# Will this change to a Trainium2 kernel pass its check?

The kernel runs 3 model parts in a row (gemma270, modernb, openelm) on the 8 cores of one Trainium2 chip. It is written with Tile and Bass and kept as a source tree under src/, which a build step joins into one file. The check builds it, runs it in the instruction-level simulator with the race detector on, and compares the outputs with a reference. The source before the change passes.

## The change

~~~diff
--- a/src/common/norms.py
+++ b/src/common/norms.py
@@ -25,9 +25,9 @@
     core.warm.fill(last, gap)
     return rstd(core, sums, n, eps)
 def rms_scale(core, out, x, gains, sums, n, eps, gap=1200):
-    shape = x.shape[1:]
+    shape = list(x.shape[1:])
     z = core.tmp("work_a", [P, *shape], F32)
     core.nc.vector.tensor_tensor(z[:], x[:], gains, ALU.mult)
     r = rms(core, sums, x[:], shape, n, eps, gap)
-    core.nc.vector.tensor_tensor(out[:], z[:], r[:].unsqueeze(1).to_broadcast([P, *shape]), ALU.mult)
+    core.nc.vector.tensor_tensor(out, z[:], r[:].unsqueeze(1).to_broadcast([P, *shape]), ALU.mult)
 
--- a/src/gemma270/qkv.py
+++ b/src/gemma270/qkv.py
@@ -19,7 +19,7 @@
     x, h, k, v = (core.tile(t + g.tag) for t in ("g.x", s + "h", s + "k", s + "v"))
     all_keys, all_vals = core.tile(s + "keys" + g.tag), core.tile(s + "vals" + g.tag)
     with as_written(core, "PE"):
-        norms.rms_scale(core, h, x, core.gain_block(G_A + 5 * i, DIM_TILES, n), core.arena.bank(g.sum_bank, [n])[:, 0:n], DIM, EPS, gap)
+        norms.rms_scale(core, h[:], x, core.gain_block(G_A + 5 * i, DIM_TILES, n), core.arena.bank(g.sum_bank, [n])[:, 0:n], DIM, EPS, gap)
         ps = view(core.arena.bank(KEY_BANK, [2 * n]), 2, n)
         for e in range(2):
             project(core, ps[:, e, :], w[s + "w_k"], cols(e), h, DIM_TILES)
--- a/src/modernb/attend.py
+++ b/src/modernb/attend.py
@@ -22,9 +22,10 @@
         if a >= len(self.score_banks):
             pe.wait_ge(self.sem["exp"], a - len(self.score_banks) + 1)
         out = self.score_banks[a % len(self.score_banks)][:, 0:512]
-        pick = core.tile("m.keys")[:, :, a, :].rearrange("p r (j i) -> p j r i", i=16)
-        pe.matmul(out, core.tile("m.q")[:, a].rearrange("p s n -> p (s n)"), pick, start=True, stop=False)
-        pe.matmul(out, core.tile("ident")[:], core.tile("m.mask")[:], start=False, stop=True).then_inc(self.sem["scores"], 1)
+        for part in range(2):
+            pick = core.tile(f"m.keys{part}")[:, :, a, :].rearrange("p r (j i) -> p j r i", i=16)
+            pe.matmul(out[:, cols(part, 256)], core.tile("m.q")[:, a].rearrange("p s n -> p (s n)"), pick, start=part == 0, stop=False, skip_group_check=True)
+        pe.matmul(out, core.tile("ident")[:], core.tile("m.mask")[:], start=False, stop=True, skip_group_check=True).then_inc(self.sem["scores"], 1)
     def top(self, a):
         v = self.core.nc.vector
         v.wait_ge(self.sem["scores"], a + 1)
@@ -66,7 +67,7 @@
             pe.wait_ge(self.sem["act_out"], a - 1)
             pe.wait_ge(self.sem["dve_out"], a - 1)
         for j in range(KEY_TILES):
-            done = pe.matmul(self.mix_banks[a % 2][:, 0:P], self.core.tile("m.vals")[:, j, cols(a)], self.pt[a % 2][:, j, :], start=j == 0, stop=j == KEY_TILES - 1)
+            done = pe.matmul(self.mix_banks[a % 2][:, 0:P], self.core.tile(f"m.vals{j // 2}")[:, j % 2, cols(a)], self.pt[a % 2][:, j, :], start=j == 0, stop=j == KEY_TILES - 1)
         done.then_inc(self.sem["mixed"], 1)
     def out(self, a, half):
         nc, rows = self.core.nc, slice(64 * half, 64 * half + 64)
@@ -75,7 +76,7 @@
         op(self.core.tile("m.mix")[rows, a, :], self.mix_banks[a % 2][rows, rows]).then_inc(self.sem[sem], 1)
     def run(self):
         core, sem = self.core, self.sem
-        tiles = [core.tile(t) for t in ("m.q", "m.keys", "m.mask", "m.vals", "m.mix", "ident")]
+        tiles = [core.tile(t) for t in ("m.q", "m.keys0", "m.keys1", "m.mask", "m.vals0", "m.vals1", "m.mix", "ident")]
         done = {(sem[k], PAIRS // 2 if k.endswith("copy") else PAIRS): [] for k in SIGNALS}
         work = [*self.score_banks, *self.turn_banks, *self.mix_banks, *self.p, *self.pt, self.tops, self.totals, self.invs]
         done[(sem["act_out"], PAIRS)] = done[(sem["dve_out"], PAIRS)] = tiles + work
--- a/src/modernb/config.py
+++ b/src/modernb/config.py
@@ -1,4 +1,5 @@
 TOKENS = 64
+HALF = 32
 DIM = 768
 DIM_TILES = 6
 PAIRS = 6
--- a/src/modernb/norm.py
+++ b/src/modernb/norm.py
@@ -1,14 +1,13 @@
 from src.common import norms
-from src.common.hw import ACT, ALU, F32, P
-from src.modernb.config import DIM, DIM_TILES, EPS, TOKENS
-def layer_norm(core, out, x, xb, first_gain, banks):
-    nc = core.nc
-    shape = [P, DIM_TILES, TOKENS]
-    spread = lambda row: row.unsqueeze(1).to_broadcast(shape)
-    sums = core.arena.bank(banks[0], [TOKENS])[:, 0:TOKENS]
-    core.warm.fill(norms.column_sums(core, sums, xb, DIM_TILES), 1600)
+from src.common.hw import ALU, F32, P
+from src.modernb.config import DIM, DIM_TILES, EPS
+def layer_norm(core, out, x, xb, first_gain, banks, gap=1600):
+    n = x.shape[2]
+    shape = [P, DIM_TILES, n]
+    sums = core.arena.bank(banks[0], [n])[:, 0:n]
+    core.warm.fill(norms.column_sums(core, sums, xb, DIM_TILES), gap)
     c = core.tmp("work_b", shape, F32)
-    nc.vector.scalar_tensor_tensor(c[:], spread(sums), -1.0 / DIM, x[:], ALU.mult, ALU.add)
-    sums = core.arena.bank(banks[1], [TOKENS])[:, 0:TOKENS]
-    norms.rms_scale(core, out, c, core.gain_block(first_gain, DIM_TILES, TOKENS), sums, DIM, EPS, 1600)
+    core.nc.vector.scalar_tensor_tensor(c[:], sums.unsqueeze(1).to_broadcast(shape), -1.0 / DIM, x, ALU.mult, ALU.add)
+    sums = core.arena.bank(banks[1], [n])[:, 0:n]
+    norms.rms_scale(core, out, c, core.gain_block(first_gain, DIM_TILES, n), sums, DIM, EPS, gap)
 
--- a/src/modernb/plan.py
+++ b/src/modernb/plan.py
@@ -1,10 +1,10 @@
 from src.common.arena import Buf
 from src.common.hw import BF16, F32, I32
 from src.common.stream import rows_of
-from src.modernb.config import DIM_TILES, HIDDEN_TILES, TOKENS
+from src.modernb.config import DIM_TILES, HALF, HIDDEN_TILES, TOKENS
 def buffers():
     n = TOKENS
-    return [
+    b = [
         Buf("m.turn_rows", [2, 4, 32], BF16, "late", "late", parts=n),
         Buf("m.turn_raw", [2, 32], BF16, "load", "late", parts=n),
         Buf("m.cos", [n], F32, "late", "m.qkv"),
@@ -15,18 +15,23 @@
         Buf("m.x", [DIM_TILES, n], BF16, "g1.postA", "m.out"),
         Buf("m.x1", [DIM_TILES, n], F32, "m.out", "m.ffn"),
         Buf("m.xb", [DIM_TILES, n], BF16, "m.out", "m.out"),
-        Buf("m.h", [DIM_TILES, n], BF16, "m.qkv", "m.qkv"),
-        Buf("m.k", [DIM_TILES, n], BF16, "m.qkv", "m.att"),
-        Buf("m.v", [768], BF16, "m.qkv", "m.att", parts=n),
-        Buf("m.q", [DIM_TILES, 2, n], BF16, "m.qkv", "m.att"),
-        Buf("m.keys", [8, DIM_TILES, n], BF16, "g1.ffnB", "m.att"),
-        Buf("m.vals", [4, 768], BF16, "g1.ffnB", "m.att"),
+        Buf("m.h", [DIM_TILES, n], BF16, "late", "m.qkv"),
+        Buf("m.q", [DIM_TILES, 2, n], BF16, "late", "m.att"),
         Buf("m.mix", [DIM_TILES, n], BF16, "m.att", "m.out"),
         Buf("m.h2", [DIM_TILES, n], BF16, "m.out", "m.ffn"),
         Buf("m.hid", [HIDDEN_TILES, n], BF16, "m.ffn", "m.ffn"),
         Buf("m.y", [DIM_TILES, n], BF16, "m.ffn", "end"),
         Buf("m.y_rows", [768], BF16, "m.ffn", "end", parts=n),
     ]
+    for part in range(2):
+        first = "m.qkv" if part else "late"
+        b += [
+            Buf(f"m.k{part}", [DIM_TILES, HALF], BF16, first, "m.att"),
+            Buf(f"m.v{part}", [768], BF16, first, "m.att", parts=HALF),
+            Buf(f"m.keys{part}", [8, DIM_TILES, HALF], BF16, "late", "m.att"),
+            Buf(f"m.vals{part}", [2, 768], BF16, "late", "m.att"),
+        ]
+    return b
 def weights(ins):
     w = lambda name: ins[f"modernb_{name}"][:, :]
     return [
--- a/src/modernb/project.py
+++ b/src/modernb/project.py
@@ -11,5 +11,5 @@
     core.warm.fill(last, 1200)
     nc.vector.tensor_tensor(x1[:], x[:], ps, ALU.add)
     nc.scalar.copy(xb[:], x1[:])
-    layer_norm(core, core.tile("m.h2"), x1, xb, G_M, (1, 2))
+    layer_norm(core, core.tile("m.h2")[:], x1[:], xb[:], G_M, (1, 2))
 
--- a/src/modernb/qkv.py
+++ b/src/modernb/qkv.py
@@ -3,50 +3,53 @@
 from src.common.hw import ACT, ALU, BF16, F32, P
 from src.common.matmul import chain, cols, project
 from src.common.order import as_written
-from src.modernb.config import DIM_TILES, G_A, TOKENS
+from src.modernb.config import DIM_TILES, G_A, HALF, TOKENS
 from src.modernb.norm import layer_norm
+def cut_of(part):
+    return slice(part * HALF, (part + 1) * HALF)
+def exchange(core):
+    return Exchange(core, [core.tile(f"m.{t}{part}") for part in range(2) for t in ("keys", "vals")], 4)
 def take(core, g):
     last = min(g.first + g.size, 2 * TOKENS)
     src = core.tile("g.x" + g.tag)[:, :, 0 : last - g.first].rearrange("p k (i s) -> p k i s", s=2)[:, :, :, 1]
     dst = core.tile("m.x")[:, :, g.first // 2 : last // 2]
     core.nc.vector.tensor_copy(dst[:, 0:5, :], src)
     core.nc.vector.tensor_copy(dst[:, 5, :], src[:, 0, :])
-def turned(core, bank, weight, h, scale):
+def turned(core, banks, weight, h, part, scale):
     nc = core.nc
-    shape = [P, DIM_TILES, TOKENS]
-    ps = view(core.arena.bank(bank, [384]), DIM_TILES, TOKENS)
+    shape = [P, DIM_TILES, HALF]
+    ps = view(core.arena.bank(banks[0], [DIM_TILES * HALF]), DIM_TILES, HALF)
     for o in range(DIM_TILES):
         project(core, ps[:, o, :], weight, cols(o), h, DIM_TILES)
     x = core.tmp("m_raw", shape, BF16)
     nc.scalar.activation(x[:], ps, ACT.Copy, scale=scale)
     a, b = core.tmp("work_a", shape, F32), core.tmp("work_b", shape, F32)
-    spread = lambda t: core.tile(t)[:].unsqueeze(1).to_broadcast(shape)
+    spread = lambda t: core.tile(t)[:, cut_of(part)].unsqueeze(1).to_broadcast(shape)
     nc.vector.tensor_tensor(a[:], x[:], spread("m.cos"), ALU.mult)
-    ps2 = view(core.arena.bank(bank + 1, [384]), DIM_TILES, TOKENS)
-    done = nc.tensor.matmul(ps2.rearrange("p k n -> p (k n)"), core.tile("turn")[:], x[:].rearrange("p k n -> p (k n)"), start=True, stop=True)
+    ps2 = view(core.arena.bank(banks[1], [DIM_TILES * HALF]), DIM_TILES, HALF)
+    flat = lambda t: t.rearrange("p k n -> p (k n)")
+    done = nc.tensor.matmul(flat(ps2), core.tile("turn")[:], flat(x[:]), start=True, stop=True)
     nc.vector.tensor_tensor(b[:], ps2, spread("m.sin"), ALU.mult)
     return a, b, done
-def qkv(core):
+def keys_values(core, part, ex, banks, gap):
     nc, w = core.nc, core.stream
-    h, k, v, q = core.tile("m.h"), core.tile("m.k"), core.tile("m.v"), core.tile("m.q")
-    keys, vals = core.tile("m.keys"), core.tile("m.vals")
-    ex = Exchange(core, [keys, vals], 2)
-    nc.gpsimd.memset(q[:], 0.0)
+    x, h = (core.tile(t)[:, :, cut_of(part)] for t in ("m.x", "m.h"))
+    k, v, keys, vals = (core.tile(f"m.{t}{part}") for t in ("k", "v", "keys", "vals"))
     with as_written(core, "PE"):
-        layer_norm(core, h, core.tile("m.x"), core.tile("m.x"), G_A, (6, 5))
-        a, b, _ = turned(core, 0, w["m.w_k"], h, 1.0)
+        layer_norm(core, h, x, x, G_A, banks[0:2], gap)
+        a, b, _ = turned(core, banks[1:3], w["m.w_k"], h, part, 1.0)
         nc.vector.tensor_tensor(k[:], a[:], b[:], ALU.add)
-        flat = lambda t: t.rearrange("p r k n -> p r (k n)")
-        ex.gather(flat(keys[:]), k[:].rearrange("p k n -> p (k n)"), "R p f -> S p R f", keys)
-        ps = core.arena.bank(2, [1024])
+        ex.gather(keys[:].rearrange("p r k n -> p r (k n)"), k[:].rearrange("p k n -> p (k n)"), "R p f -> S p R f", keys)
         for half in range(2):
-            chain(core, ps[0:TOKENS, 512 * half : 512 * half + 384], [(h[:, d, :], w["m.w_v"][:, d, 384 * half : 384 * half + 384]) for d in range(DIM_TILES)])
-            nc.scalar.copy(v[:, 384 * half : 384 * half + 384], ps[0:TOKENS, 512 * half : 512 * half + 384])
+            ps, out = core.arena.bank(banks[half], [384]), slice(384 * half, 384 * half + 384)
+            chain(core, ps[0:HALF, 0:384], [(h[:, d, :], w["m.w_v"][:, d, out]) for d in range(DIM_TILES)])
+            nc.scalar.copy(v[:, out], ps[0:HALF, 0:384])
         ex.gather(vals[:], v[:], "R (j i) e -> S (R i) j e", vals, i=16)
-        a, b, matmul = turned(core, 4, w["m.w_q"], h, 0.125)
-        for half in range(2):
-            rows = slice(64 * half, 64 * half + 64)
-            done = nc.vector.tensor_tensor(q[rows, :, half, :], a[rows], b[rows], ALU.add)
-    ex.close()
+def queries(core, part, banks):
+    with as_written(core, "PE"):
+        a, b, matmul = turned(core, banks, core.stream["m.w_q"], core.tile("m.h")[:, :, cut_of(part)], part, 0.125)
+    for head in range(2):
+        rows = slice(64 * head, 64 * head + 64)
+        done = core.nc.vector.tensor_tensor(core.tile("m.q")[rows, :, head, cut_of(part)], a[rows], b[rows], ALU.add)
     return matmul, done
 
--- a/src/schedule.py
+++ b/src/schedule.py
@@ -108,11 +108,15 @@
     with behind(core, *ffn.end):
         g_attend.attend(core, 1, B)
         ffn.add(warm=False)
+        m_qkv.take(core, A)
         g_project.project_out(core, 1, B)
-        m_qkv.take(core, A)
         late_tables(core)
     core.stream.release("g1.w_o")
-    ffn = Ffn(core, 1, B)
+    core.nc.gpsimd.memset(core.tile("m.q")[:], 0.0)
+    core.ex = m_qkv.exchange(core)
+    m_qkv.keys_values(core, 0, core.ex, (3, 3, 3), gap=0)
+    _, done = m_qkv.queries(core, 0, (3, 3))
+    ffn = Ffn(core, 1, B, [done])
     core.stream.release(*g_plan.gated_weights(1))
     with behind(core, *ffn.end):
         ffn.add()
@@ -126,13 +130,15 @@
     gemma(core)
     weights = o_plan.weights(core.ins)
     core.stream.queue(weights[:3])
-    last = m_qkv.qkv(core)
+    m_qkv.keys_values(core, 1, core.ex, (6, 5, 4), gap=1600)
+    core.ex.close()
+    last = m_qkv.queries(core, 1, (6, 5))
     core.stream.release("m.w_k", "m.w_v", "m.w_q")
     with behind(core, *last):
         for n in range(5):
             o_cache.key_columns(core, n)
     core.stream.release("o.k_past")
-    core.stream.hold(core.tile("m.keys"), core.tile("m.vals"))
+    core.stream.hold(core.tile("m.keys1"), core.tile("m.vals1"))
     core.stream.queue([*o_plan.cache(core)[1:], *weights[3:]])
     m_attend.attend(core)
     for g in (A, B):
~~~

## Review

The diff moves half of the modernb key, value and query work ahead of the last gemma Ffn in src/schedule.py and passes bank 3 three times to keys_values. What surrounds the two schedule hunks: which phases are open, what is released or queued there, and what runs between the early half and the second half?

~~~text
$ cat -n src/schedule.py | sed -n '80,158p'
80	    second_layer(core, first_layer(core))
81	def first_layer(core):
82	    g_attend.attend(core, 0, A)
83	    g_project.project_out(core, 0, A)
84	    ffn = Ffn(core, 0, A)
85	    with behind(core, *ffn.end):
86	        g_attend.attend(core, 0, B)
87	    ffn.add(warm=False)
88	    core.ex = g_qkv.exchange(core, 1)
89	    g_qkv.tables(core, 1)
90	    g_qkv.keys_values(core, 1, A, core.ex, gap=0)
91	    g_project.project_out(core, 0, B)
92	    core.stream.release("g0.w_o")
93	    _, turned = g_qkv.queries(core, 1, A)
94	    ffn = Ffn(core, 0, B, [turned])
95	    core.stream.release(*g_plan.gated_weights(0))
96	    return ffn
97	def second_layer(core, before):
98	    with behind(core, *before.end):
99	        before.add(warm=False)
100	        g_attend.attend(core, 1, A)
101	    g_qkv.keys_values(core, 1, B, core.ex, gap=0)
102	    core.ex.close()
103	    g_project.project_out(core, 1, A, warm=False)
104	    core.stream.hold(core.tile("g1.keysB"), core.tile("g1.valsB"))
105	    _, turned = g_qkv.queries(core, 1, B)
106	    core.stream.release("g1.w_k", "g1.w_v", "g1.w_q")
107	    ffn = Ffn(core, 1, A, [turned])
108	    with behind(core, *ffn.end):
109	        g_attend.attend(core, 1, B)
110	        ffn.add(warm=False)
111	        g_project.project_out(core, 1, B)
112	        m_qkv.take(core, A)
113	        late_tables(core)
114	    core.stream.release("g1.w_o")
115	    ffn = Ffn(core, 1, B)
116	    core.stream.release(*g_plan.gated_weights(1))
117	    with behind(core, *ffn.end):
118	        ffn.add()
119	        m_qkv.take(core, B)
120	def run(tc, stack, ins, outs):
121	    arena = Arena(tc, stack, buffers(), STAGES)
122	    scratch = stack.enter_context(tc.sbuf_pool(name="scratch", bufs=2))
123	    core = core_module.Core(tc, ins, outs, arena, scratch)
124	    core.stream = Stream(core)
125	    begin(core)
126	    gemma(core)
127	    weights = o_plan.weights(core.ins)
128	    core.stream.queue(weights[:3])
129	    last = m_qkv.qkv(core)
130	    core.stream.release("m.w_k", "m.w_v", "m.w_q")
131	    with behind(core, *last):
132	        for n in range(5):
133	            o_cache.key_columns(core, n)
134	    core.stream.release("o.k_past")
135	    core.stream.hold(core.tile("m.keys"), core.tile("m.vals"))
136	    core.stream.queue([*o_plan.cache(core)[1:], *weights[3:]])
137	    m_attend.attend(core)
138	    for g in (A, B):
139	        g_output.finish(core, g)
140	        g_output.send(core, g, (0, 1))
141	    m_project.project_out(core)
142	    core.stream.release("m.w_o")
143	    m_ffn.ffn(core)
144	    core.stream.release("m.w_gate", "m.w_up", "m.w_down")
145	    o_cache.value_rows(core)
146	    core.stream.release("o.v_past")
147	    o_qkv.take(core)
148	    o_qkv.qkv(core)
149	    m_output.send(core)
150	    core.nc.gpsimd.memset(core.tile("o.q")[:], 0.0)
151	    o_qkv.place(core)
152	    o_attend.attend(core)
153	    o_project.project_out(core)
154	    o_ffn.ffn(core)
155	    o_output.finish(core)
~~~

Those lines place m_qkv.take(core, A) before the new keys_values of part 0, and m_qkv.take(core, B) after it; take writes m.x columns from g.first // 2 on. Which columns does group A fill, where are A and B defined, and which banks and stage lists are named beside them?

~~~text
$ grep -rnE '^(A|B|STAGES|[A-Z_]+_BANKS?|[A-Z_]+) *=|Group\(|class Group|sum_bank|"late"|arena\.bank\(' src/gemma270
src/gemma270/config.py:1:LAYERS = 2
src/gemma270/config.py:2:DIM_TILES = 5
src/gemma270/config.py:3:DIM = 640
src/gemma270/config.py:4:HEADS = 4
src/gemma270/config.py:5:HEAD = 256
src/gemma270/config.py:6:HIDDEN_TILES = 16
src/gemma270/config.py:7:EPS = 1e-6
src/gemma270/config.py:8:TOKENS = 160
src/gemma270/config.py:9:class Group:
src/gemma270/config.py:18:        self.out_bank, self.sum_bank, self.query_banks = banks["out"], banks["sums"], banks["queries"]
src/gemma270/config.py:19:A = Group("A", 0, 64, 4, scores=(4, 5), turn=(0, 1), mix=6, out=3, sums=3, queries=(6,))
src/gemma270/config.py:20:B = Group("B", 64, 96, 2, scores=(4, 5, 6, 7), turn=(0, 1), mix=2, out=2, sums=1, queries=(6, 2))
src/gemma270/config.py:21:GROUPS = (A, B)
src/gemma270/config.py:22:HIDDEN_BANKS = (0, 1, 7)
src/gemma270/output.py:12:        ps = view(core.arena.bank(banks[s], [640], BF16), DIM_TILES, 128)
src/gemma270/project.py:8:    bank = core.arena.bank(g.out_bank, [DIM_TILES * n])
src/gemma270/project.py:9:    own = g.sum_bank == g.out_bank
src/gemma270/project.py:14:    sums = core.arena.bank(g.sum_bank, [n])[:, 0:n] if sums is None else sums
src/gemma270/project.py:32:    sums = core.arena.bank(g.sum_bank, [n])[:, 0:n]
src/gemma270/plan.py:5:STAGES = ["g0.preA", "g0.preB", "g0.attA", "g0.outA", "g0.ffnA", "g0.attB", "g0.postA", "g1.preA", "g0.outB", "g0.ffnB"]
src/gemma270/attend.py:7:BANK_KEYS = 512
src/gemma270/attend.py:21:        ps = core.arena.bank(g.score_banks[core.scores % len(g.score_banks)], [size])
src/gemma270/attend.py:35:        ps = view(core.arena.bank(g.turn_banks[core.turns % 2], [512], BF16), 4, P)
src/gemma270/attend.py:41:    ps = view(core.arena.bank(g.mix_bank, [256]), 2, P)
src/gemma270/load.py:14:        got = view(core.arena.bank(half, [480], BF16), 2 * len(tiles), 80)
src/gemma270/load.py:25:        got = view(core.arena.bank(2 + j, [160], BF16), 2, 80)
src/gemma270/qkv.py:22:        norms.rms_scale(core, h, x, core.gain_block(G_A + 5 * i, DIM_TILES, n), core.arena.bank(g.sum_bank, [n])[:, 0:n], DIM, EPS, gap)
src/gemma270/qkv.py:23:        ps = view(core.arena.bank(KEY_BANK, [2 * n]), 2, n)
src/gemma270/qkv.py:26:        ps_v = core.arena.bank(VALUE_BANK, [256])
src/gemma270/qkv.py:28:        sums = core.arena.bank(g.sum_bank, [n])[:, 0:n]
src/gemma270/qkv.py:42:        ps = core.arena.bank(g.query_banks[j], [heads * 2 * n])[:, 0 : heads * 2 * n].rearrange("p (h e n) -> p h e n", h=heads, e=2)
src/gemma270/qkv.py:55:    sums = core.arena.bank(g.sum_bank, [g.blocks])
~~~

Group A starts at 0 with 64 tokens, so take fills m.x columns 0 to 31, the half that part 0 reads; HIDDEN_BANKS is (0, 1, 7). At lines 94 and 107 schedule.py hands the second result of g_qkv.queries to Ffn. The new m_qkv.exchange(core) passes Exchange four destinations and a last argument of 4: what does Exchange do with its semaphores and last argument?

~~~text
$ cat -n src/common/exchange.py | sed -n '1,60p'
1	from contextlib import ExitStack
2	from src.common.hw import ALL_CORES
3	class Exchange:
4	    def __init__(self, core, outs, sems):
5	        self.stack = ExitStack()
6	        self.cc = self.stack.enter_context(core.tc.collective(replica_groups=ALL_CORES, shared_outs=[o[:] for o in outs], sems=sems))
7	        self.slot = 0
8	    def gather(self, dst, src, pattern, whole, **sizes):
9	        sem = self.cc.sems[self.slot]
10	        self.slot += 1
11	        inc = self.cc.remote_dma_broadcast_einops(dst, src, remote_sem=sem, repeat=pattern, sizes=sizes or None)
12	        self.cc.wait_inc(sem, inc, acquire=[whole[:]])
13	        return self.cc.last_trigger
14	    def close(self):
15	        self.stack.close()
~~~

Exchange takes one semaphore per gather, so four gathers meet four semaphores, opens a collective over the outs and keeps it open until close. Does the collective in lib/ limit the semaphores or the number of destinations?

~~~text
$ grep -rnE 'def collective|def remote_dma_broadcast_einops|def wait_inc|shared_outs|last_trigger|class .*Collective|acquire=' lib/concourse
(library or docs, not printed)
~~~

The collective's body and any limit on semaphores or outs stay open. The diff now hands [done] from m_qkv.queries to Ffn in src/schedule.py and runs bank 3 right before it. How does Ffn, in the gated code it builds on, use its last argument, and which banks does it hold?

~~~text
$ cat -n src/common/gated.py | sed -n '1,60p'
1	from src.common.hw import ALU, BF16, F32, P
2	from src.common.order import after
3	LAG = 2
4	class Step:
5	    def __init__(self, tiles, projections, weights, downs, down_weights):
6	        self.tiles, self.projections, self.weights, self.downs, self.down_weights = tiles, projections, weights, downs, down_weights
7	    def groups(self):
8	        sizes = [m for _, m in self.tiles]
9	        cuts = [i for i in range(len(sizes)) if i == 0 or sizes[i] != sizes[i - 1]] + [len(sizes)]
10	        return [(slice(a, b), sizes[a]) for a, b in zip(cuts, cuts[1:])]
11	class Gated:
12	    def __init__(self, core):
13	        self.core = core
14	        self.full, self.scaled, self.active, self.hidden, self.down = (core.tc.alloc_semaphore(f"gated_{k}") for k in ("full", "scaled", "active", "hidden", "down"))
15	    def run(self, name, steps, n, banks, hid, func, uses, r=None, behind=()):
16	        core, nc = self.core, self.core.nc
17	        most = max(len(s.tiles) for s in steps)
18	        ring = [core.arena.bank(b, [most * 2 * n]) for b in banks]
19	        acts = [core.tmp("act", [P, most, n], BF16) for _ in range(2)]
20	        gates = [core.tmp("gate", [P, most, n], F32) for _ in range(2)] if r is not None else []
21	        done = {(self.full, len(steps)): [], (self.active, len(steps)): []}
22	        if gates:
23	            done[(self.scaled, len(steps))] = []
24	        with core.tc.tile_critical(name=name, done=done) as section:
25	            core.act.enter(section, func)
26	            views = [[self.view(ring[t % len(ring)], s, n, j) for j in range(2)] for t, s in enumerate(steps)]
27	            self.project(steps, views, len(ring), done)
28	            self.activate(steps, views, gates, acts, func, r is not None)
29	            self.multiply(steps, views, gates, acts, hid, r)
30	            done[(self.hidden, len(steps))] = [*ring, *acts, *gates]
31	            done.setdefault((self.down, len(steps)), []).extend([hid, *uses])
32	        after(core, section, *behind)
33	        anchors = [nc.tensor.nop(), nc.vector.nop(), nc.scalar.nop()]
34	        for x in anchors:
35	            after(core, x, section)
36	        return anchors
37	    def view(self, bank, step, n, j):
38	        k = len(step.tiles)
39	        return bank[:, 0 : k * 2 * n].rearrange("p (f j n) -> p f j n", f=k, j=2)[:, :, j, :]
40	    def project(self, steps, views, ring, done):
41	        pe = self.core.nc.tensor
42	        for t, s in enumerate(steps):
43	            if t >= ring:
44	                pe.wait_ge(self.hidden, t - ring + 1)
45	            for f, (_, m) in enumerate(s.tiles):
46	                for j in range(2):
47	                    pairs = s.projections[f][j]
48	                    for i, (lhsT, rhs) in enumerate(pairs):
49	                        mm = pe.matmul(views[t][j][0:m, f, :], lhsT, rhs, start=i == 0, stop=i == len(pairs) - 1)
50	            mm.then_inc(self.full, 1)
51	            done.setdefault((self.full, t + 1), []).extend(s.weights)
52	            if t >= LAG:
53	                self.lower(steps, t - LAG, done)
54	        for t in range(max(0, len(steps) - LAG), len(steps)):
55	            self.lower(steps, t, done)
56	    def lower(self, steps, t, done):
57	        pe = self.core.nc.tensor
58	        pe.wait_ge(self.hidden, t + 1)
59	        s, end = steps[t], t == len(steps) - 1
60	        for f, triples in enumerate(s.downs):
~~~

Gated runs as a critical section over its ring of banks, followed by a nop on each of three engines, and after(core, section, *behind) takes the section as later and the argument behind of run as earlier. Which other lines in src/ call rms_scale or layer_norm or name the split tiles, where is the stage late in the order, and where are the m. weights queued?

~~~text
$ grep -rnE 'rms_scale|layer_norm|m\.(keys|vals|k|v|h)"|STAGES|"late"|m_plan|stream\.(queue|hold|release)|HIDDEN_BANKS|m_raw' src
src/modernb/norm.py:4:def layer_norm(core, out, x, xb, first_gain, banks):
src/modernb/norm.py:13:    norms.rms_scale(core, out, c, core.gain_block(first_gain, DIM_TILES, TOKENS), sums, DIM, EPS, 1600)
src/modernb/project.py:5:from src.modernb.norm import layer_norm
src/modernb/project.py:14:    layer_norm(core, core.tile("m.h2"), x1, xb, G_M, (1, 2))
src/modernb/plan.py:8:        Buf("m.turn_rows", [2, 4, 32], BF16, "late", "late", parts=n),
src/modernb/plan.py:9:        Buf("m.turn_raw", [2, 32], BF16, "load", "late", parts=n),
src/modernb/plan.py:10:        Buf("m.cos", [n], F32, "late", "m.qkv"),
src/modernb/plan.py:11:        Buf("m.sin", [n], F32, "late", "m.qkv"),
src/modernb/plan.py:12:        Buf("m.key_pos", [512], I32, "late", "late"),
src/modernb/plan.py:13:        Buf("m.gap", [512], F32, "late", "late"),
src/modernb/plan.py:14:        Buf("m.mask", [512], BF16, "late", "m.att"),
src/modernb/plan.py:18:        Buf("m.h", [DIM_TILES, n], BF16, "m.qkv", "m.qkv"),
src/modernb/plan.py:19:        Buf("m.k", [DIM_TILES, n], BF16, "m.qkv", "m.att"),
src/modernb/plan.py:20:        Buf("m.v", [768], BF16, "m.qkv", "m.att", parts=n),
src/modernb/plan.py:22:        Buf("m.keys", [8, DIM_TILES, n], BF16, "g1.ffnB", "m.att"),
src/modernb/plan.py:23:        Buf("m.vals", [4, 768], BF16, "g1.ffnB", "m.att"),
src/modernb/attend.py:25:        pick = core.tile("m.keys")[:, :, a, :].rearrange("p r (j i) -> p j r i", i=16)
src/modernb/attend.py:69:            done = pe.matmul(self.mix_banks[a % 2][:, 0:P], self.core.tile("m.vals")[:, j, cols(a)], self.pt[a % 2][:, j, :], start=j == 0, stop=j == KEY_TILES - 1)
src/modernb/attend.py:78:        tiles = [core.tile(t) for t in ("m.q", "m.keys", "m.mask", "m.vals", "m.mix", "ident")]
src/modernb/qkv.py:7:from src.modernb.norm import layer_norm
src/modernb/qkv.py:20:    x = core.tmp("m_raw", shape, BF16)
src/modernb/qkv.py:31:    h, k, v, q = core.tile("m.h"), core.tile("m.k"), core.tile("m.v"), core.tile("m.q")
src/modernb/qkv.py:32:    keys, vals = core.tile("m.keys"), core.tile("m.vals")
src/modernb/qkv.py:36:        layer_norm(core, h, core.tile("m.x"), core.tile("m.x"), G_A, (6, 5))
src/schedule.py:9:from src.modernb import attend as m_attend, config as m_config, ffn as m_ffn, load as m_load, output as m_output, plan as m_plan, project as m_project, qkv as m_qkv
src/schedule.py:11:STAGES = ["load"] + g_plan.STAGES[:-2] + ["late"] + g_plan.STAGES[-2:]
src/schedule.py:12:STAGES += ["o.cache", "m.qkv", "m.att", "m.out", "m.ffn", "o.qkv", "o.att", "o.out", "o.ffn", "end"]
src/schedule.py:15:        Buf("tables", [132], F32, "load", "late"),
src/schedule.py:17:        Buf("gain_rows2", [128], BF16, "load", "late", parts=70),
src/schedule.py:23:        Buf("turn", [128], BF16, "late", "end"),
src/schedule.py:24:        Buf("owner", [4], BF16, "late", "end"),
src/schedule.py:26:        Buf("where", [2], F32, "load", "late"),
src/schedule.py:29:    return shared + g_plan.buffers() + m_plan.buffers() + o_plan.buffers()
src/schedule.py:48:    stream.queue([x, weights[0], turn, *weights[1:]])
src/schedule.py:70:    core.stream.queue([*g_plan.weights(core.ins, 1), keys, *m_plan.weights(core.ins)])
src/schedule.py:75:    core.stream.release("g0.w_k", "g0.w_v", "g0.w_q")
src/schedule.py:92:    core.stream.release("g0.w_o")
src/schedule.py:95:    core.stream.release(*g_plan.gated_weights(0))
src/schedule.py:104:    core.stream.hold(core.tile("g1.keysB"), core.tile("g1.valsB"))
src/schedule.py:106:    core.stream.release("g1.w_k", "g1.w_v", "g1.w_q")
(58 lines in all)
~~~

The stage late stands before the last two gemma stages, modernb's project.py and qkv.py call layer_norm, norm.py defines it, and the diff edits all three, and schedule.py line 70 queues the m. weights behind those of gemma layer 1 and keys. Part 0 now needs w_k, w_v and w_q before the last gated weights are released: how does Stream order loads, slots, hold and release?

~~~text
$ cat -n src/common/stream.py | sed -n '1,75p'
1	RING = 6
2	ROW = 512
3	class Stream:
4	    def __init__(self, core):
5	        self.core = core
6	        self.tiles = {}
7	        self.sems = [core.tc.alloc_semaphore(f"load{i}") for i in range(RING)]
8	        self.count = 0
9	        self.held = []
10	        self.waiting, self.live = [], {}
11	    def aside(self, queue, name, tile, pieces):
12	        sem = self.core.tc.alloc_semaphore(name)
13	        with self.core.tc.tile_critical(name=name, done={(sem, 16 * len(pieces)): [tile]}):
14	            for place, src in pieces:
15	                queue.dma_start(out=tile[place], in_=src).then_inc(sem, 16)
16	    def into(self, tile, pieces):
17	        nc = self.core.nc
18	        pieces = [cut for place, src in pieces for cut in short_rows(tile[place], src)]
19	        sem = self.sems[self.count % RING]
20	        self.count += 1
21	        with self.core.tc.tile_critical(name=f"load{self.count}", done={(sem, 16 * len(pieces)): [tile, *self.held]}):
22	            if self.held:
23	                nc.sync.keepalive_nop([nc.sync.lower_ap(t[:]) for t in self.held])
24	                self.held = []
25	            for dst, src in pieces:
26	                nc.sync.dma_start(out=dst, in_=src).then_inc(sem, 16)
27	    def load(self, name, source, shape, parts=128):
28	        t = self.core.arena.chunk(name, shape, parts=parts)
29	        self.live[name] = self.core.arena.last_chunk
30	        self.into(t, source if isinstance(source, list) else [((slice(0, parts),), source)])
31	        self.tiles[name] = t
32	    def queue(self, loads):
33	        self.waiting += loads
34	        self.pump()
35	    def release(self, *names):
36	        for name in names:
37	            del self.live[name]
38	        self.pump()
39	    def pump(self):
40	        while self.waiting and (len(self.waiting[0]) == 2 or self.free(self.waiting[0][2])):
41	            x = self.waiting.pop(0)
42	            self.into(*x) if len(x) == 2 else self.load(*x)
43	    def free(self, shape):
44	        lo, hi = self.core.arena.next_chunk(shape)
45	        return all(hi <= a or b <= lo for a, b in self.live.values())
46	    def hold(self, *tiles):
47	        self.held += tiles
48	    def __getitem__(self, name):
49	        return self.tiles[name]
50	def short_rows(dst, src):
51	    n = src.shape[-1]
52	    if n < 2 * ROW:
53	        return [(dst, src)]
54	    at = lambda t, c: t[(*[slice(None)] * (len(t.shape) - 1), slice(c, min(c + ROW, n)))]
55	    return [(at(dst, c), at(src, c)) for c in range(0, n, ROW)]
56	def rows_of(ap, tiles):
57	    return ap.rearrange("(k p) n -> p k n", k=tiles)
~~~

Stream loads a chunk once next_chunk meets no live chunk, and __getitem__ needs the name loaded already. Open hazards: m.w_q not loaded before line 115, arena bytes from stage late, bank 3 reuse, and the score matmul of part 1 with start=False. For the last: which lines of bass_interp.py decide what start writes outside its own columns?

~~~text
$ grep -rnE 'has_written|pending_zero|zero_region|start_tensor_calc|accumulate_flag|\.start_flag|is_start|psum_zero|accum_bits|skip_group_check|zero region' lib/concourse/bass_interp.py
(nothing)
~~~

The grep in bass_interp.py returned nothing, so it did not show what start clears. The hazard in src/modernb/attend.py stays: part 1 begins columns 256 to 511 of the score bank with start=False. What do the pages in docs/ say of a start=False write to columns not yet written since a start in the same bank?

~~~text
$ grep -rnE 'skip_group_check|start=False|has.written|pending.zero|zero.region|start=True.*(bank|clear|zero|region)|(2 ?KB|2KiB|whole bank).*(start|clear|zero)' docs
(library or docs, not printed)
~~~

The docs cover the score hazard: a start=True matmul clears its bank's written bits in the 32-partition quadrants that its output touches, for part 0 all four, so part 1 with start=False overwrites its own columns and the mask matmul adds. The Stream lines tie load order to core.arena.next_chunk. In src/common/arena.py, how is the chunk ring sized and placed beside staged Bufs, and how are banks allocated?

~~~text
$ cat -n src/common/arena.py | sed -n '1,75p'
1	from src.common.hw import BANK_BYTES, BANK_F32, BF16, F32, P, width
2	SBUF_BYTES = 207 * 1024
3	SCRATCH_BYTES = 27 * 1024 + 512
4	class Buf:
5	    def __init__(self, name, shape, dtype, first, last, parts=P):
6	        self.name, self.shape, self.dtype, self.first, self.last, self.parts = name, list(shape), dtype, first, last, parts
7	        size = width(dtype)
8	        for n in shape:
9	            size *= n
10	        self.bytes = -(-size // 32) * 32
11	        self.offset = None
12	def lay_out(bufs, stages):
13	    order = {s: i for i, s in enumerate(stages)}
14	    top, done = 0, []
15	    for b in sorted(bufs, key=lambda b: -b.bytes):
16	        lo, hi = order[b.first], order[b.last]
17	        assert lo <= hi, b.name
18	        near = sorted((d for d in done if order[d.first] <= hi and order[d.last] >= lo), key=lambda d: d.offset)
19	        at = 0
20	        for d in near:
21	            if at + b.bytes <= d.offset:
22	                break
23	            at = max(at, d.offset + d.bytes)
24	        b.offset = at
25	        done.append(b)
26	        top = max(top, at + b.bytes)
27	    return top
28	class Arena:
29	    def __init__(self, tc, stack, bufs, stages):
30	        self.bufs = {b.name: b for b in bufs}
31	        assert len(self.bufs) == len(bufs)
32	        self.fixed = lay_out(bufs, stages)
33	        self.ring_bytes = (SBUF_BYTES - SCRATCH_BYTES - self.fixed) // 64 * 64
34	        print("bytes: fixed", self.fixed, "ring", self.ring_bytes)
35	        assert self.ring_bytes > 0
36	        self.sbuf = stack.enter_context(tc.sbuf_pool(name="arena", bufs=1))
37	        self.psum = stack.enter_context(tc.psum_pool(name="banks", bufs=1))
38	        self.at = 0
39	        self.count = 0
40	        self.tiles = {}
41	    def tile(self, name):
42	        if name not in self.tiles:
43	            b = self.bufs[name]
44	            self.tiles[name] = self.sbuf.tile([b.parts, *b.shape], b.dtype, name=f"a_{b.name}", tag=f"a_{b.name}", offset=b.offset)
45	        return self.tiles[name]
46	    def chunk(self, name, shape, dtype=BF16, parts=P):
47	        at, self.at = self.last_chunk = self.next_chunk(shape, dtype)
48	        return self.sbuf.tile([parts, *shape], dtype, name=f"w_{name}", tag=f"w_{name}", offset=self.fixed + at)
49	    def next_chunk(self, shape, dtype=BF16):
50	        size = width(dtype)
51	        for n in shape:
52	            size *= n
53	        size = -(-size // 64) * 64
54	        at = self.at if self.at + size <= self.ring_bytes else 0
55	        return at, at + size
56	    def bank(self, first, shape, dtype=F32, parts=P):
57	        size = width(dtype)
58	        for n in shape:
59	            size *= n
60	        banks = -(-size // BANK_BYTES)
61	        assert first + banks <= 8
62	        self.count += 1
63	        whole = self.psum.tile([P, banks * BANK_F32 * 4 // width(dtype)], dtype, name=f"b{first}_{self.count}", tag=f"b{first}_{self.count}", offset=first * BANK_BYTES)
64	        return whole
65	def view(tile, *dims, parts=P, start=0):
66	    n = 1
67	    for d in dims:
68	        n *= d
69	    flat = tile[0:parts, start : start + n]
70	    if len(dims) == 1:
71	        return flat
72	    names = "abcd"[: len(dims)]
73	    return flat.rearrange(f"p ({' '.join(names)}) -> p {' '.join(names)}", **dict(zip(names, dims)))
~~~

The lines printed so far show no ring or fixed size; that part stays open. The schedule names g_plan.STAGES and g_plan.weights, and plan.py in src/gemma270 holds STAGES at line 5. Which buffers are live around the end of the gemma stages, and in what order and shape are the layer weights queued?

~~~text
$ cat -n src/gemma270/plan.py | sed -n '1,75p'
1	from src.common.arena import Buf
2	from src.common.hw import BF16, F32, I32
3	from src.common.stream import rows_of
4	from src.gemma270.config import A, DIM_TILES, GROUPS, HIDDEN_TILES, LAYERS, TOKENS
5	STAGES = ["g0.preA", "g0.preB", "g0.attA", "g0.outA", "g0.ffnA", "g0.attB", "g0.postA", "g1.preA", "g0.outB", "g0.ffnB"]
6	STAGES += ["g1.attA", "g1.preB", "g1.outA", "g1.ffnA", "g1.attB", "g1.postA", "g1.outB", "g1.ffnB", "g1.postB"]
7	def buffers():
8	    n = TOKENS
9	    b = [
10	        Buf("g.x_rows", [2, 640], BF16, "load", "load", parts=80),
11	        Buf("g.turn_rows", [2, 2, 128], BF16, "load", "load", parts=80),
12	        Buf("g.cos", [n], F32, "load", "g1.preA"),
13	        Buf("g.sin", [n], F32, "load", "g1.preA"),
14	        Buf("g.key_pos", [256], I32, "load", "g0.preB"),
15	        Buf("g.mask", [256], BF16, "g0.preB", "g1.attB"),
16	        Buf("g.y", [DIM_TILES, n], BF16, "m.att", "m.out"),
17	    ]
18	    for g in GROUPS:
19	        b.append(Buf("g.x" + g.tag, [DIM_TILES, g.size], F32, "load", "m.att"))
20	        b.append(Buf("g.y_rows" + g.tag, [2, 640], BF16, "m.att", "end", parts=g.size // 2))
21	    for i in range(LAYERS):
22	        for kind in ("qc", "qs", "kc", "ks"):
23	            b.append(Buf(f"g{i}.{kind}", [2, n], F32, f"g{i}.preA" if i == 0 else "g0.postA", f"g{i}.preB"))
24	        for g in GROUPS:
25	            s, t, m = f"g{i}.", g.tag, g.size
26	            early = "load" if i == 0 else "g0.ffnA"
27	            end = "attB" if g is A else "ffnB"
28	            b += [
29	                Buf(s + "h" + t, [DIM_TILES, m], BF16, s + "pre" + t, s + "pre" + ("B" if i == 0 else t)),
30	                Buf(s + "k" + t, [2, m], BF16, s + "pre" + t, s + "att" + t),
31	                Buf(s + "v" + t, [256], BF16, s + "pre" + t, s + "att" + t, parts=m),
32	                Buf(s + "q" + t, [2, g.blocks, 4, 32], BF16, s + "pre" + t, s + "att" + t),
33	                Buf(s + "qsq" + t, [2, g.blocks, 4, 32], BF16, s + "pre" + t, s + "att" + t),
34	                Buf(s + "rq" + t, [g.blocks], F32, s + "att" + t, s + "att" + t),
35	                Buf(s + "keys" + t, [8, 2, m], BF16, early, s + "attB"),
36	                Buf(s + "vals" + t, [g.key_tiles, 256], BF16, early, s + "attB"),
37	                Buf(s + "mix" + t, [2, 4, m], BF16, s + "att" + t, s + "out" + t),
38	                Buf(s + "h2" + t, [DIM_TILES, m], BF16, s + "out" + t, s + end),
39	                Buf(s + "r2" + t, [m], F32, s + "out" + t, s + end),
40	                Buf(s + "eps2" + t, [m], F32, s + "out" + t, f"g{i}.postA" if g is A else "g1.postB" if i else "g1.preB"),
41	                Buf(s + "hid" + t, [HIDDEN_TILES, m], BF16, s + "ffn" + t, s + end),
42	            ]
43	    return b
44	def weights(ins, i):
45	    w = lambda name: ins[f"gemma270_{name}"][i]
46	    s = f"g{i}."
47	    loads = [
48	        (s + "w_k", rows_of(w("w_k"), 5), [5, 256]),
49	        (s + "w_v", rows_of(w("w_v"), 5), [5, 256]),
50	        (s + "w_q", rows_of(w("w_q"), 5), [5, 1024]),
51	        (s + "w_o", rows_of(w("w_o"), 8), [8, 640]),
52	    ]
53	    for c in range(4):
54	        cols = slice(512 * c, 512 * c + 512)
55	        loads.append((f"{s}w_gate{c}", rows_of(w("w_gate")[:, cols], 5), [5, 512]))
56	        loads.append((f"{s}w_up{c}", rows_of(w("w_up")[:, cols], 5), [5, 512]))
57	        loads.append((f"{s}w_down{c}", rows_of(w("w_down")[cols, :], 4), [4, 640]))
58	    return loads
59	def gated_weights(i):
60	    return [f"g{i}.w_{kind}{c}" for c in range(4) for kind in ("gate", "up", "down")]
~~~

STAGES ends with g1.ffnB and g1.postB, so late follows g1.outB; keys and vals of layer 1 end at g1.attB. w_gate to w_down of layer 1 are 12 chunks; ring size is open. Where are m.cos, m.sin, turn and gain_block made, does cols give slices, and which banks does Ffn name?

~~~text
$ grep -rnE 'def (cols|gain_block|late_tables|column_sums|project|chain|tmp|fill|bank)\b|return slice|m\.cos|m\.sin|tile\("turn"\)|gains?\[|m_load\.|Exchange\(|HIDDEN_BANKS|down_bank|class Ffn|def __init__\(self, core, i, g|x\[:, [a-z], :\]|cols\([a-z]+, [0-9]+\)|work_b"' src
src/modernb/norm.py:10:    c = core.tmp("work_b", shape, F32)
src/modernb/plan.py:10:        Buf("m.cos", [n], F32, "late", "m.qkv"),
src/modernb/plan.py:11:        Buf("m.sin", [n], F32, "late", "m.qkv"),
src/modernb/load.py:12:    for j, name in enumerate(("m.cos", "m.sin")):
src/modernb/load.py:14:    for j, name in enumerate(("m.cos", "m.sin")):
src/modernb/qkv.py:22:    a, b = core.tmp("work_a", shape, F32), core.tmp("work_b", shape, F32)
src/modernb/qkv.py:24:    nc.vector.tensor_tensor(a[:], x[:], spread("m.cos"), ALU.mult)
src/modernb/qkv.py:26:    done = nc.tensor.matmul(ps2.rearrange("p k n -> p (k n)"), core.tile("turn")[:], x[:].rearrange("p k n -> p (k n)"), start=True, stop=True)
src/modernb/qkv.py:27:    nc.vector.tensor_tensor(b[:], ps2, spread("m.sin"), ALU.mult)
src/modernb/qkv.py:33:    ex = Exchange(core, [keys, vals], 2)
src/schedule.py:41:    stream.aside(nc.scalar, "gains", gains[0], consts.gain_pieces(0, g_config.early_gains(core.ins)))
src/schedule.py:43:    stream.aside(nc.scalar, "late_gains", gains[1], consts.gain_pieces(18, rows))
src/schedule.py:45:    for name, load in (("angles", m_load.loads(core)), ("tables", consts.table_load(core)), ("mine", consts.mine_load(core))):
src/schedule.py:50:    consts.gain_columns(core, gains[0], 0, 18)
src/schedule.py:58:def late_tables(core):
src/schedule.py:60:    m_load.key_positions(core)
src/schedule.py:61:    m_load.to_columns(core)
src/schedule.py:62:    m_load.mask(core)
src/common/warm.py:9:    def fill(self, last, ns):
src/common/arena.py:56:    def bank(self, first, shape, dtype=F32, parts=P):
src/common/core.py:16:    def tmp(self, tag, shape, dtype, bufs=2):
src/common/core.py:25:    def gain_block(self, first, tiles, n):
src/common/gated.py:40:    def project(self, steps, views, ring, done):
src/common/consts.py:48:    core.nc.vector.tensor_copy(core.tile("turn")[:], raw[:, 0:P])
src/common/rope.py:8:    b = core.tmp("work_b", [P, 2, n], F32)
src/common/rope.py:19:    b = core.tmp("work_b", [P, heads, 2, n], F32)
src/common/matmul.py:1:def chain(core, out, pairs, start=True, stop=True):
src/common/matmul.py:6:def project(core, out, weight, cols, act, tiles):
src/common/matmul.py:8:def cols(i, n=128):
src/common/matmul.py:9:    return slice(i * n, (i + 1) * n)
src/common/norms.py:2:def column_sums(core, out, src, tiles, ones=None):
src/gemma270/config.py:22:HIDDEN_BANKS = (0, 1, 7)
src/gemma270/ffn.py:4:from src.gemma270.config import DIM_TILES, G_M2, HIDDEN_BANKS, HIDDEN_TILES
src/gemma270/ffn.py:6:class Ffn:
src/gemma270/ffn.py:7:    def __init__(self, core, i, g, behind=()):
src/gemma270/ffn.py:13:        self.end = core.gated.run(f"{s}ffn{g.tag}", steps, g.size, HIDDEN_BANKS, hid, ACT.Gelu_apprx_tanh, [h, r, self.bank], r, behind)
src/gemma270/qkv.py:16:    return Exchange(core, [core.tile(f"g{i}.{t}{g.tag}") for g in GROUPS for t in ("keys", "vals")], 4)
src/openelm/project.py:14:    ex = Exchange(core, [whole], 1)
src/openelm/project.py:17:        pairs = [(w["o.w_ox"][:, g, cols(o)], mx[:, g, :]) for g in range(4)]
src/openelm/qkv.py:45:    last = nc.tensor.matmul(turned[:, 0:24], core.tile("turn")[:], x[:], start=True, stop=True)
~~~

The grep showed cols(i, n) giving consecutive blocks, late_tables in schedule.py calling m_load.key_positions, to_columns and mask, Ffn's HIDDEN_BANKS and behind argument, and the four-gather Exchange of gemma270/qkv.py; it did not show project and column_sums bodies. Ring size, the collective's body and self.bank's number remain unread. Does the changed kernel pass the check with these still open?

## Verdict

1. The change splits modernb keys, values and queries into 32-token halves; part 0 runs before Ffn(core, 1, B), part 1 after gemma.
2. Inputs: group A has first 0, size 64 (config.py 19), so take(A) fills m.x columns 0 to 31, which part 0 reads. late_tables precedes it.
3. Scores: part 0's start=True clears the bits of the whole bank (docs, PSUM page), so part 1's start=False overwrites columns 256 to 511. Key index 2*part+j matches vals{part}[:, j].
4. Bank 3: each arena.bank call makes a tile at a fixed offset (arena.py 56-64); in the diff each tenant is read before the next is allocated. HIDDEN_BANKS is (0, 1, 7); B's out and sums are 2 and 1. Closed on those lines, assuming Tile orders overlapping tiles.
5. Exchange: g1's closes at schedule.py 102 before the new one opens; four gathers take four separate semaphores (exchange.py 9-10). The collective's body was not read: open, likely sound.
6. SBUF: STAGES puts late after g1.outB, before g1.ffnB; the new Bufs start at late or m.qkv, at or before first use. The ring size was not seen, so whether m.w_q is loaded before line 115 is the weightiest open risk: by then only g1 gated chunks, 61440 bytes (12 * 5120), need stay of layer 1, so likely loaded.
7. Ffn passes the vector add on as behind (gated.py 32), and that add needs nothing from Ffn B. Likely passes.

Forecast: passes.

## The check

~~~text
tile_stack_gemma270_modernb_openelm.py: 44 modules, 1648 lines
Relative error of output 0 in the simulator: 5.274e-03
Relative error of output 1 in the simulator: 6.055e-03
Relative error of output 2 in the simulator: 6.588e-03
1 passed
~~~

## What the pass rests on

The check passed, with the ring size and the collective unread. The change rests on one start=True in src/modernb/attend.py that clears the bank for both score halves. The earlier docs grep pointed to lines 156 to 173 of 02-psum.md: what does the simulator raise when start=False meets set bits and the group check is skipped?

~~~text
$ cat -n docs/trainium-docs/memories/02-psum.md | sed -n '154,175p'
(library or docs, not printed)
~~~

The other side lies in the changed src/modernb/attend.py: which banks are the score banks, in what order are they reused over the pairs, and which instructions read the scores between two uses of a bank?

~~~text
$ cat -n src/modernb/attend.py | sed -n '1,60p'
1	from src.common.arena import view
2	from src.common.hw import ACT, ALU, AX, BF16, F32, P
3	from src.common.matmul import cols
4	from src.common.order import after
5	from src.modernb.config import KEY_TILES, PAIRS
6	SCORE_BANKS, TURN_BANKS, MIX_BANKS = (0, 1, 2), (3, 4), (5, 6)
7	SIGNALS = ("scores", "top", "exp", "inverse", "scaled", "turned", "act_copy", "dve_copy", "mixed", "act_out", "dve_out")
8	class Attention:
9	    def __init__(self, core):
10	        self.core = core
11	        self.sem = {k: core.tc.alloc_semaphore(f"attend_{k}") for k in SIGNALS}
12	        banks = lambda numbers, n, dtype=F32: [core.arena.bank(b, [n], dtype) for b in numbers]
13	        self.score_banks, self.mix_banks = banks(SCORE_BANKS, 512), banks(MIX_BANKS, P)
14	        self.turn_banks = banks(TURN_BANKS, 512, BF16)
15	        self.p = [core.tmp("probs", [P, 512], BF16) for _ in range(2)]
16	        self.pt = [core.tmp("turned", [P, KEY_TILES, P], BF16) for _ in range(2)]
17	        self.tops, self.totals, self.invs = (core.tmp(t, [P, PAIRS], F32, 1) for t in ("m_tops", "m_totals", "m_invs"))
18	    def copied(self, engine, a):
19	        engine.wait_ge(self.sem["dve_copy" if a % 2 else "act_copy"], a // 2 + 1)
20	    def scores(self, a):
21	        pe, core = self.core.nc.tensor, self.core
22	        if a >= len(self.score_banks):
23	            pe.wait_ge(self.sem["exp"], a - len(self.score_banks) + 1)
24	        out = self.score_banks[a % len(self.score_banks)][:, 0:512]
25	        for part in range(2):
26	            pick = core.tile(f"m.keys{part}")[:, :, a, :].rearrange("p r (j i) -> p j r i", i=16)
27	            pe.matmul(out[:, cols(part, 256)], core.tile("m.q")[:, a].rearrange("p s n -> p (s n)"), pick, start=part == 0, stop=False, skip_group_check=True)
28	        pe.matmul(out, core.tile("ident")[:], core.tile("m.mask")[:], start=False, stop=True, skip_group_check=True).then_inc(self.sem["scores"], 1)
29	    def top(self, a):
30	        v = self.core.nc.vector
31	        v.wait_ge(self.sem["scores"], a + 1)
32	        out = self.tops[:, a : a + 1]
33	        v.tensor_reduce(out, self.score_banks[a % 3][:, 0:512], AX.X, ALU.max, negate=True).then_inc(self.sem["top"], 1)
34	    def exponentials(self, a):
35	        act = self.core.nc.scalar
36	        act.wait_ge(self.sem["top"], a + 1)
37	        if a >= 2:
38	            act.wait_ge(self.sem["turned"], a - 1)
39	        column = slice(a, a + 1)
40	        act.activation(self.p[a % 2][:], self.score_banks[a % 3][:, 0:512], ACT.Exp, bias=self.tops[:, column], accum_out=self.totals[:, column]).then_inc(self.sem["exp"], 1)
41	    def normalize(self, a):
42	        v, column = self.core.nc.vector, slice(a, a + 1)
43	        v.wait_ge(self.sem["exp"], a + 1)
44	        v.reciprocal(self.invs[:, column], self.totals[:, column]).then_inc(self.sem["inverse"], 1)
45	        v.wait_ge(self.sem["inverse"], a + 1)
46	        v.tensor_scalar(self.p[a % 2][:], self.p[a % 2][:], self.invs[:, column], None, ALU.mult).then_inc(self.sem["scaled"], 1)
47	    def turn(self, a):
48	        pe = self.core.nc.tensor
49	        pe.wait_ge(self.sem["scaled"], a + 1)
50	        if a >= 2:
51	            self.copied(pe, a - 2)
52	        out = view(self.turn_banks[a % 2], KEY_TILES, P)
53	        for j in range(KEY_TILES):
54	            done = pe.transpose(out[:, j, :], self.p[a % 2][:, cols(j)], self.core.tile("ident")[:])
55	        done.then_inc(self.sem["turned"], 1)
56	    def copy(self, a):
57	        nc = self.core.nc
58	        engine, op, sem = (nc.vector, nc.vector.tensor_copy, "dve_copy") if a % 2 else (nc.scalar, nc.scalar.copy, "act_copy")
59	        engine.wait_ge(self.sem["turned"], a + 1)
60	        if a >= 2:
~~~

By the docs lines, the simulator raises when a start=False matmul would add onto bytes that a different tensor last wrote, and a transpose with 1- or 2-byte output sets no bits there. The score banks are 0, 1 and 2. schedule.py runs o_cache.key_columns just before m_attend: which banks do the cache lines use, and by matmul or by transpose?

~~~text
$ grep -rnE 'bank\(|transpose\(|matmul\(|def key_columns|def value_rows|BANK' src/openelm/cache.py
7:def key_columns(core, n):
9:    ps = view(core.arena.bank(4 + n % 3, [1024], BF16), SLOTS, KEY_PARTS)
13:            nc.tensor.transpose(out, past[:, c, k, 64 * j : 64 * j + 64], core.tile("ident")[0:KEY_PARTS, 0:KEY_PARTS])
16:def value_rows(core):
~~~

key_columns transposes into banks 4, 5 and 6, so it leaves the score banks alone; Gated wrote HIDDEN_BANKS 0, 1 and 7 by matmul for gemma, and the last tenant of bank 0 between them was not traced. Does the first score matmul on bank 0 raise when its start flag is gone?

The start flag on part 0 in src/modernb/attend.py line 27 is the clear for both score halves: it drops the written bits of the whole bank, so part 1 overwrites its columns and the mask adds. Without it, part 1 meets bits that gemma's gated matmuls likely left set in bank 0, under bytes of a different tensor. The simulator should refuse that accumulation with a "potentially conflicting with" message, a bad read, as skip_group_check does not turn off the data check.

~~~diff
--- a/src/modernb/attend.py
+++ b/src/modernb/attend.py
@@ -24,7 +24,7 @@
         out = self.score_banks[a % len(self.score_banks)][:, 0:512]
         for part in range(2):
             pick = core.tile(f"m.keys{part}")[:, :, a, :].rearrange("p r (j i) -> p j r i", i=16)
-            pe.matmul(out[:, cols(part, 256)], core.tile("m.q")[:, a].rearrange("p s n -> p (s n)"), pick, start=part == 0, stop=False, skip_group_check=True)
+            pe.matmul(out[:, cols(part, 256)], core.tile("m.q")[:, a].rearrange("p s n -> p (s n)"), pick, start=False, stop=False, skip_group_check=True)
         pe.matmul(out, core.tile("ident")[:], core.tile("m.mask")[:], start=False, stop=True, skip_group_check=True).then_inc(self.sem["scores"], 1)
     def top(self, a):
         v = self.core.nc.vector
~~~

Bad read: the build should succeed, and in the simulator a score matmul into bank 0 should raise "potentially conflicting with" another tensor that last wrote those bytes.

~~~text
tile_stack_gemma270_modernb_openelm.py: 44 modules, 1648 lines
E   concourse.bass_interp.WorkerFailure: Worker process crashed during simulation: 1 (exit code 1), 2 (exit code 1), 3 (exit code 1), 4 (exit code 1), 5 (exit code 1), 6 (exit code 1), 7 (exit code 1), 8 (exit code 1)
E   Worker 1 raised RuntimeError: Attempt to read data for psum tensor b0_141_3594 (id: 141) accessed memory that's potentially conflicting with
E     - b0_120_2931 (debug: Some(OpDebugInfo(OpDebugInfoData { op_name: None, tensorizer_id: None, filename: Some("tile_stack_gemma270_modernb_openelm.py"), lineno: Some(78), bass_funcname: Some("common_arena__Arena.bank"), kernel_name: Some("test_tile_stack_gemma270_modernb_openelm:timed_kernel"), 
E    [len(self.mem_ids) = 188]
E   caused by RuntimeError: in instruction I-3612: OpDebugInfo(OpDebugInfoData { op_name: None, tensorizer_id: None, filename: Some("tile_stack_gemma270_modernb_openelm.py"), lineno: Some(926), bass_funcname: Some("modernb_attend__Attention.scores"), kernel_name: Some("test_tile_stack_gemma270_modernb_openelm:timed_kernel"), 
E   (The other workers' errors are in this exception's `raised`, and on stderr.)
1 failed
~~~

## Why

In the changed src/modernb/attend.py part 0's matmul, the first of each pair into its score bank, carries start=True; part 1, on columns 256 to 511, carries start=False. By docs/trainium-docs/memories/02-psum.md, start=True clears the written bits of the bank in which its output starts, on the 32-partition quadrants it writes; start=False adds where a bit is set, and the simulator raises if another tensor was the last to write the bytes added to. The changed kernel passed; with start=False on both parts, Attention.scores raised "potentially conflicting with" for b0_141, naming b0_120, an earlier tile of bank 0. The runs do not isolate part 1's overwrite, bank 3, the exchange or the load order. In these runs the scores held when the first matmul of a pair into its bank carried start=True, and failed when none did.

Read before the verdict: src/schedule.py:80-158, src/common/exchange.py:1-60, src/common/gated.py:1-60, src/common/stream.py:1-75, src/common/arena.py:1-75, src/gemma270/plan.py:1-75.
